# Will this change to a Trainium2 kernel pass its check?

The kernel runs 3 model parts in a row (fnetb, mingru, cerebras) on the 8 cores of one Trainium2 chip. It is written with Tile and Bass and kept as a source tree under src/, which a build step joins into one file. The check builds it, runs it in the instruction-level simulator with the race detector on, and compares the outputs with a reference. The source before the change passes.

## The change

~~~diff
--- a/src/common/stream.py
+++ b/src/common/stream.py
@@ -21,9 +21,13 @@
                 nc.sync.dma_start(out=dst, in_=src).then_inc(self.ring[slot], 16)
                 taken[slot] += 1
             done.update({(self.ring[i], 16 * n): [pairs[0][0].tensor.ap()] for i, n in enumerate(taken) if n})
+        self.wait(section)
+    def store(self, out, in_):
+        self.wait(self.env.nc.sync.dma_start(out=out, in_=in_).ins)
+    def wait(self, ins):
         if self.gate is not None:
             info = mybir.DependencyInfo(mybir.DependencyClass.Sync, mybir.DependencyReason.DATA)
-            tc.add_manual_dep(section, self.gate.ins.name, info, reason="the stream rests during a transfer")
+            self.env.tc.add_manual_dep(ins, self.gate.ins.name, info, reason="the stream rests during a transfer")
             self.gate = None
     @staticmethod
     def pieces(dst, src):
--- a/src/schedule.py
+++ b/src/schedule.py
@@ -14,7 +14,7 @@
         exchange.gather_dram(self.env, self.everyone[:, :, :], self.rows[:])
     def store(self):
         for here, there, p in ((EARLY, slice(0, 128), 16), (LATE, slice(128, 1024), 112)):
-            self.env.nc.sync.dma_start(out=self.out[there, :].rearrange("(r p) d -> r p d", p=p), in_=self.everyone[:, here, :])
+            self.env.stream.store(self.out[there, :].rearrange("(r p) d -> r p d", p=p), self.everyone[:, here, :])
 def run(env):
     with env.tc.manual_schedule():
         stages(env)
~~~

## Review

The diff moves the gate wait of src/common/stream.py into a helper and gives the output stores a path through it. This look reads the whole stream file: where is the gate set, what is the ring, and which instructions does the wait attach to?

~~~text
$ cat -n src/common/stream.py | sed -n '1,60p'
1	from concourse import mybir
2	DEPTH, PIECE = 8, 300 << 10
3	class Stream:
4	    def __init__(self, env):
5	        self.env, self.gate, self.count = env, None, 0
6	        self.ring = [env.tc.alloc_semaphore(f"stream{i}") for i in range(DEPTH)]
7	    def rest(self, arriving):
8	        one = arriving[0:1, 0:1] if len(arriving.shape) == 2 else arriving[0:1, 0, 0:1]
9	        self.gate = self.env.nc.gpsimd.tensor_copy(self.env.arena["k.mark"][:], one)
10	    def load(self, dst, src):
11	        self.loads([(dst, src)])
12	    def loads(self, pairs):
13	        pieces = [piece for dst, src in pairs for piece in self.pieces(dst, src)]
14	        nc, tc, done, taken = self.env.nc, self.env.tc, {}, [0] * DEPTH
15	        with tc.tile_critical(name=f"load{self.count}", done=done) as section:
16	            for dst, src in pieces:
17	                slot = self.count % DEPTH
18	                self.count += 1
19	                if taken[slot]:
20	                    nc.sync.wait_ge(self.ring[slot], 16 * taken[slot])
21	                nc.sync.dma_start(out=dst, in_=src).then_inc(self.ring[slot], 16)
22	                taken[slot] += 1
23	            done.update({(self.ring[i], 16 * n): [pairs[0][0].tensor.ap()] for i, n in enumerate(taken) if n})
24	        if self.gate is not None:
25	            info = mybir.DependencyInfo(mybir.DependencyClass.Sync, mybir.DependencyReason.DATA)
26	            tc.add_manual_dep(section, self.gate.ins.name, info, reason="the stream rests during a transfer")
27	            self.gate = None
28	    @staticmethod
29	    def pieces(dst, src):
30	        if len(dst.shape) == 2:
31	            return [(dst, src)]
32	        p, k, n = dst.shape
33	        step = max(1, PIECE // (p * n * 2))
34	        spans = [slice(i, min(i + step, k)) for i in range(0, k, step)]
35	        return [(dst[:, some, :], src[:, some, :]) for some in spans]
~~~

The gate is a gpsimd tensor_copy into k.mark made by rest (line 9); line 26 attached it to the next load section and line 27 then cleared it. Following rest, load, loads and store from this file: who calls them, and could the new store consume a gate that a later load needed?

~~~text
$ grep -rnE 'stream|\.rest\(|k\.mark|add_manual_dep|\.store\(' src
src/main.py:8:from src.common.stream import Stream
src/main.py:20:        env.stream = Stream(env)
src/schedule.py:41:    mingru.rest(env, lambda: (attend.clear_mask(env), c_load.qkv(env)))
src/common/stream.py:6:        self.ring = [env.tc.alloc_semaphore(f"stream{i}") for i in range(DEPTH)]
src/common/stream.py:9:        self.gate = self.env.nc.gpsimd.tensor_copy(self.env.arena["k.mark"][:], one)
src/common/stream.py:26:            tc.add_manual_dep(section, self.gate.ins.name, info, reason="the stream rests during a transfer")
src/common/consts.py:12:        Buf("k.mark", (1, 1), BF16),
src/common/env.py:4:        self.consts = self.stream = self.fill = None
src/fnetb/load.py:4:    a, ins, load = env.arena, env.ins, env.stream.load
src/fnetb/load.py:9:    env.stream.loads([(a["f.cs"][here, w, :], table[there, :]) for w, table in tables for here, there in own])
src/fnetb/load.py:14:    env.stream.loads([(a["f.xown"][here, :], ins["fnetb_x"][there, :]) for here, there in own])
src/fnetb/load.py:16:    a, ins, load = env.arena, env.ins, env.stream.load
src/mingru/flow.py:7:    env.stream.rest(env.arena["m.hT"][:])
src/mingru/flow.py:13:    env.stream.rest(flat[0])
src/mingru/flow.py:21:    env.stream.rest(env.arena["m.yall"][:])
src/mingru/load.py:4:        env.stream.load(env.arena[f"m.w{n}"][:], env.ins[f"mingru_w_{n}"].rearrange("(k p) c -> p k c", p=128))
src/mingru/load.py:6:    env.stream.load(env.arena["m.wo"][:], env.ins["mingru_w_o"].rearrange("(c p) d -> p c d", p=P))
src/mingru/load.py:8:    a, ins, load, n = env.arena, env.ins, env.stream.load, FF // CHUNKS
src/cerebras/flow.py:18:        out.store()
src/cerebras/dense.py:22:    env.stream.rest(a["c.oparts"][:])
src/cerebras/dense.py:35:    env.stream.rest(a["c.xall"][:])
src/cerebras/load.py:5:    env.stream.loads([(tile[w::run, :, :], src[w, :, :, :]) for w in range(run)])
src/cerebras/load.py:12:        env.stream.load(env.arena[f"c.w{n}"][:], env.ins[f"cerebras_w_{n}"].rearrange("(k p) c -> p k c", p=128))
src/cerebras/load.py:14:    env.stream.load(env.arena["c.wo"][:], env.ins["cerebras_w_o"].rearrange("(h p) d -> p h d", p=128))
src/cerebras/load.py:17:    env.stream.load(env.arena[f"c.w{n}"][:], src)
~~~

Alongside the callers, the second hunk of the diff lies in src/schedule.py. Which order do the stages, the last gather and the output stores have, and which memory do the stores read?

~~~text
$ cat -n src/schedule.py | sed -n '1,60p'
1	from src.cerebras import attend, flow as cerebras, keys, load as c_load
2	from src.common import exchange, pe
3	from src.common.arena import BF16, Ring
4	from src.common.fill import Fill, Wait
5	from src.common.rows import EARLY, LATE
6	from src.fnetb import flow as fnetb, load as f_load
7	from src.mingru import flow as mingru, load as m_load
8	CHAIN, KEYS = (0, 1, 2, 3), (6, 7)
9	class Rows:
10	    def __init__(self, env, i, rows):
11	        self.env, self.out, self.rows = env, env.outs[i], env.arena[rows]
12	        self.everyone = env.nc.dram_tensor(f"rows{i}", [8, 128, 768], BF16, addr_space="Shared")
13	    def share(self):
14	        exchange.gather_dram(self.env, self.everyone[:, :, :], self.rows[:])
15	    def store(self):
16	        for here, there, p in ((EARLY, slice(0, 128), 16), (LATE, slice(128, 1024), 112)):
17	            self.env.nc.sync.dma_start(out=self.out[there, :].rearrange("(r p) d -> r p d", p=p), in_=self.everyone[:, here, :])
18	def run(env):
19	    with env.tc.manual_schedule():
20	        stages(env)
21	def stages(env):
22	    a = env.arena
23	    env.fill = fill = Fill(lambda us: pe.keep_warm(env, 5, us))
24	    ring = Ring(a, KEYS)
25	    f_load.inputs(env)
26	    f_load.weights(env)
27	    m_load.gates(env)
28	    env.warm(8)
29	    m_load.out(env)
30	    m_load.mlp(env, 0, ("gate",))
31	    fnetb.run(env)
32	    mingru.share(env)
33	    env.warm(8)
34	    for h in range(3):
35	        c_load.keys(env, h)
36	        fill.add(keys.flip(env, h, ring))
37	    mingru.scan(env)
38	    outputs = [Rows(env, 0, "f.y"), Rows(env, 1, "m.y")]
39	    outputs[0].share()
40	    fill(9)
41	    mingru.rest(env, lambda: (attend.clear_mask(env), c_load.qkv(env)))
42	    fill(13)
43	    cerebras.chain(env, CHAIN, outputs)
~~~

The grep shows one store caller, src/cerebras/flow.py line 18, and five rest callers, among them lines 22 and 35 of src/cerebras/dense.py; schedule.py shows the stores reading the shared DRAM tensor of Rows. From line 18: what surrounds the stores in program order, and which rest comes before them?

~~~text
$ cat -n src/cerebras/flow.py | sed -n '1,50p'
1	from src.cerebras import attend, dense, load, qkv
2	def chain(env, banks, outputs):
3	    for h in range(3):
4	        load.values(env, h)
5	    load.out(env)
6	    load.dense(env, "up")
7	    qkv.inputs(env, banks)
8	    outputs[1].share()
9	    env.fill.drain()
10	    qkv.project(env, banks)
11	    attend.scores(env, banks)
12	    attend.values(env, banks)
13	    dense.project_out(env, banks)
14	    load.dense(env, "down")
15	    env.warm(5)
16	    dense.second_norm(env, banks)
17	    for out in outputs:
18	        out.store()
19	    env.warm(8)
20	    dense.flip(env, banks)
21	    dense.up(env, banks)
22	    dense.down(env, banks)
23	    env.warm(5)
24	    dense.finish(env, banks)
~~~

Still from the grep: src/cerebras/dense.py sets a gate on c.oparts at line 22 and on c.xall at line 35. What writes these two tiles, on which queues, and what follows each rest?

~~~text
$ cat -n src/cerebras/dense.py | sed -n '1,75p'
1	from concourse import mybir
2	from src.cerebras.config import EPS, KD, KF, NB, NH, THIRDS
3	from src.common import exchange, norm, pe, wide
4	from src.common.arena import Ring
5	ALU = mybir.AluOpType
6	ACT = mybir.ActivationFunctionType
7	def sums(env, parts, banks, bias, more=False):
8	    out = []
9	    for n, c in enumerate(THIRDS):
10	        bank = env.arena.bank(banks[n], (16, 512))
11	        env.consts.add_row(bank[:], bias, first=n * 512, start=True)
12	        env.nc.tensor.matmul(bank[:], env.consts.fold[0 : parts.shape[0], :], parts[:, c], start=False, stop=not more)
13	        out.append(bank)
14	    return out
15	def project_out(env, banks):
16	    a, nc = env.arena, env.nc
17	    for n, c in enumerate(THIRDS):
18	        bank = a.bank(banks[n], (NB, 512))
19	        pe.chain(env, bank[:], [(a["c.mixT"][:, h, :], a["c.wo"][:, h, c]) for h in range(NH)])
20	        (nc.vector.tensor_copy if n == 1 else nc.scalar.copy)(a["c.opart"][:, c], bank[:])
21	    exchange.swap_rows(env, a["c.oparts"][:], a["c.opart"][:])
22	    env.stream.rest(a["c.oparts"][:])
23	def second_norm(env, banks):
24	    a, nc, own, x = env.arena, env.nc, env.consts.own, env.arena["m.yall"]
25	    out = sums(env, a["c.oparts"], banks, "cerebras_b_o", more=True)
26	    for n, pieces in enumerate((((0, 512, 0),), ((0, 256, 512), (256, 512, 0)), ((0, 512, 256),))):
27	        for i, (lo, hi, skip) in enumerate(pieces):
28	            nc.tensor.matmul(out[n][:, lo:hi], own[:], x[:, skip : skip + hi - lo], start=False, stop=i == len(pieces) - 1)
29	    x2, xhat = a["c.x2"], a["c.xhat2"]
30	    for n, c in enumerate(THIRDS):
31	        (nc.vector.tensor_copy if n == 1 else nc.scalar.copy)(x2[:, c], out[n][:])
32	    mean, rstd = norm.mean_rstd(env, "c.n2", [x2[:, c] for c in THIRDS], EPS)
33	    nc.vector.tensor_scalar(xhat[:], x2[:], mean, rstd, ALU.subtract, ALU.mult)
34	    exchange.gather_rows(env, a["c.xall"][:], xhat[:], halves=2)
35	    env.stream.rest(a["c.xall"][:])
36	def flip(env, banks):
37	    a, col = env.arena, env.consts.col
38	    for k0 in range(0, KD, 6):
39	        bank = pe.flip(env, Ring(a, banks[2 + k0 // 6 :]), [a["c.xall"][:, k * 128 : (k + 1) * 128] for k in range(k0, k0 + 6)])
40	        for k in range(k0, k0 + 6):
41	            pe.scaled(env, a["c.h2T"][:, k, :], bank[:, k - k0, :], col("cerebras_g_m", k), col("cerebras_b_m", k), "act" if k % 2 else "dve")
42	def up(env, banks):
43	    a, nc, hid = env.arena, env.nc, env.arena["c.hid"]
44	    for n in range(2):
45	        cols = slice(n * 384, (n + 1) * 384)
46	        bank = wide.multiply(env, a.bank(banks[n], (128, 384)), a["c.h2T"], a["c.wup"], cols, ("cerebras_b_up",), n * 384)
47	        nc.scalar.activation(hid[:, cols], bank[:], ACT.Gelu_apprx_tanh)
48	    for n in range(2):
49	        bank = pe.flip(env, Ring(a, banks[2 + n :]), [hid[:, (3 * n + i) * 128 : (3 * n + i + 1) * 128] for i in range(3)])
50	        (nc.scalar.copy if n else nc.vector.tensor_copy)(a["c.hidT"][:, 3 * n : 3 * n + 3, :], bank[:])
51	def down(env, banks):
52	    a, nc = env.arena, env.nc
53	    for n, c in enumerate(THIRDS):
54	        bank = a.bank(banks[n], (128, 512))
55	        pe.chain(env, bank[:], [(a["c.hidT"][:, f, :], a["c.wdown"][:, f, c]) for f in range(KF)])
56	        (nc.vector.tensor_copy if n == 1 else nc.scalar.copy)(a["c.part"][:, c], bank[:])
57	    exchange.swap_rows(env, a["c.parts"][:], a["c.part"][:], halves=2)
58	def finish(env, banks):
59	    a, nc = env.arena, env.nc
60	    out = sums(env, a["c.parts"], banks, "cerebras_b_down")
61	    for n, c in enumerate(THIRDS):
62	        nc.vector.tensor_add(a["c.y"][:, c], out[n][:], a["c.x2"][:, c])
63	    exchange.gather_rows(env, a["c.yall"][:], a["c.y"][:], halves=2)
64	    nc.sync.dma_start(out=env.outs[2][:, :], in_=a["c.yall"][:])
~~~

schedule.py line 14 fills the shared rows through exchange.gather_dram, and the stores read them. What transfers does the exchange module define, and on which engines and semaphores do they run?

~~~text
$ grep -rnE '.*' src/common/exchange.py
1:CORES = [list(range(8))]
2:def send(env, dst, src, **pattern):
3:    tc, pool = env.tc, env.nc.gpsimd
4:    landed, left = (tc.alloc_semaphore(f"{kind}_{env.sends}", fresh=True) for kind in ("landed", "left"))
5:    with tc.tile_critical(name=f"send{env.sends}", done={(landed, 16): [dst.tensor.ap()], (left, pool.remote_dma_broadcast_local_sem_inc): [src.tensor.ap()]}):
6:        first = dict(bir_kernel_barrier=CORES) if env.sends == 0 else {}
7:        pool.remote_dma_broadcast_einops(dst, src, remote_sem=landed, local_sem=left, **first, **pattern)
8:    env.sends += 1
9:    env.arena.sent(dst, src)
10:def gather_rows(env, dst, src, halves=1):
11:    send(env, dst, src, repeat="R (h i) f -> S (h R i) f", sizes={"h": halves})
12:def swap_rows(env, dst, src, halves=1):
13:    send(env, dst, src, rearrange="R (h S i) f -> S (R h i) f", sizes={"h": halves})
14:def broadcast(env, dst, src, **pattern):
15:    tc, sent = env.tc, env.nc.gpsimd.remote_dma_broadcast_local_sem_inc
16:    with tc.collective(replica_groups=CORES, shared_outs=[dst], sems=2) as cc:
17:        landed, left = cc.sems[0], cc.sems[1]
18:        inc = cc.remote_dma_broadcast_einops(dst, src, remote_sem=landed, local_sem=left, **pattern)
19:        cc.wait_inc(left, sent, acquire_for_writing=[src])
20:        cc.wait_inc(landed, inc, acquire=[dst])
21:    env.arena.sent(dst, src)
22:def gather(env, dst, src):
23:    broadcast(env, dst, src, repeat="R p f -> S p R f")
24:def gather_dram(env, dst, src):
25:    broadcast(env, dst, src, repeat="R p f -> S R p f")
26:def swap(env, dst, src):
27:    broadcast(env, dst, src, rearrange="R p S f -> S p R f")
~~~

In dense.py line 35 sets a gate on c.xall after the gather_rows of line 34, and cerebras/flow.py line 18 issues the stores next, so the first store takes that gate; flow.py line 14 has already taken the gate of line 22. From the call in the diff: which objects does add_manual_dep accept, and where does the library handle it?

~~~text
$ grep -rnE 'def add_manual_dep|add_manual_dep\(|manual_dep|def tile_critical|def add_sync_dep|max_waits|MAX_WAIT|too many.*wait' lib/concourse
(library or docs, not printed)
~~~

The same dense.py lines leave open where the gate's copy, c.xall and the later tiles stand in memory. Following rest and c.xall: where are c.xall, c.yall and c.wdown placed?

~~~text
$ grep -rnE 'c\.xall|c\.yall|c\.wdown|c\.oparts|c\.parts|def sent|nc\.sync|\"f\.y\"|\"m\.y\"' src
src/schedule.py:17:            self.env.nc.sync.dma_start(out=self.out[there, :].rearrange("(r p) d -> r p d", p=p), in_=self.everyone[:, here, :])
src/schedule.py:38:    outputs = [Rows(env, 0, "f.y"), Rows(env, 1, "m.y")]
src/common/arena.py:54:    def sent(self, dst, src):
src/common/rehearse.py:64:    def sent(self, dst, src):
src/common/stream.py:20:                    nc.sync.wait_ge(self.ring[slot], 16 * taken[slot])
src/common/stream.py:21:                nc.sync.dma_start(out=dst, in_=src).then_inc(self.ring[slot], 16)
src/fnetb/plan.py:23:    Buf("f.y", (128, D), BF16),
src/fnetb/load.py:7:    own = rows.own(env.index(env.nc.sync))
src/mingru/flow.py:20:    exchange.gather_rows(env, env.arena["m.yall"][:], env.arena["m.y"][EARLY, :])
src/mingru/mlp.py:14:        nc.vector.tensor_add(x2[:, c], bank[:], a["f.y"][:, c])
src/mingru/mlp.py:37:        nc.vector.tensor_add(a["m.y"][:, c], out[n][:], a["m.x2"][:, c])
src/mingru/plan.py:22:    Buf("m.y", (128, D), BF16),
src/cerebras/plan.py:11:    Buf("c.wdown", (128, KF, D), BF16),
src/cerebras/plan.py:25:    Buf("c.oparts", (NB, D), BF16, pinned=True),
src/cerebras/plan.py:28:    Buf("c.xall", (128, D), BF16, pinned=True),
src/cerebras/plan.py:33:    Buf("c.parts", (128, D), BF16, pinned=True),
src/cerebras/plan.py:35:    Buf("c.yall", (128, D), BF16, pinned=True),
src/cerebras/dense.py:21:    exchange.swap_rows(env, a["c.oparts"][:], a["c.opart"][:])
src/cerebras/dense.py:22:    env.stream.rest(a["c.oparts"][:])
src/cerebras/dense.py:25:    out = sums(env, a["c.oparts"], banks, "cerebras_b_o", more=True)
src/cerebras/dense.py:34:    exchange.gather_rows(env, a["c.xall"][:], xhat[:], halves=2)
src/cerebras/dense.py:35:    env.stream.rest(a["c.xall"][:])
src/cerebras/dense.py:39:        bank = pe.flip(env, Ring(a, banks[2 + k0 // 6 :]), [a["c.xall"][:, k * 128 : (k + 1) * 128] for k in range(k0, k0 + 6)])
src/cerebras/dense.py:55:        pe.chain(env, bank[:], [(a["c.hidT"][:, f, :], a["c.wdown"][:, f, c]) for f in range(KF)])
src/cerebras/dense.py:57:    exchange.swap_rows(env, a["c.parts"][:], a["c.part"][:], halves=2)
src/cerebras/dense.py:60:    out = sums(env, a["c.parts"], banks, "cerebras_b_down")
src/cerebras/dense.py:63:    exchange.gather_rows(env, a["c.yall"][:], a["c.y"][:], halves=2)
src/cerebras/dense.py:64:    nc.sync.dma_start(out=env.outs[2][:, :], in_=a["c.yall"][:])
~~~

The grep pointed to lib/concourse/tile_rust.pyi line 675 for add_manual_dep, and to lib/concourse/open_sends.py lines 657 and 694 for a refusal about sends; the grep of src gave no placement for c.xall beyond pinned. Which arguments does add_manual_dep take, may it follow the instruction, and what does a Sync DATA dependency enforce?

~~~text
$ cat -n lib/concourse/tile_rust.pyi | sed -n '655,732p'
(library or docs, not printed)
~~~

The same grep pointed to lib/concourse/tile.py line 1696, where the library itself adds a manual dependency. Does it pass a bare instruction in the first place, as the new store does with the ins of a dma_start?

~~~text
$ cat -n lib/concourse/tile.py | sed -n '1680,1710p'
(library or docs, not printed)
~~~

The send of c.xall is traced before the gate; open_sends.py lines 657 and 694 were the places the grep gave. What does open_sends.py require of a send and its wait, and could the dependency of the store violate it?

~~~text
$ cat -n lib/concourse/open_sends.py | sed -n '635,710p'
(library or docs, not printed)
~~~

tile_rust.pyi lines 671 to 682 take an instruction first and a name second; with Sync the first waits until the named one finishes, apart from exceptions listed there. tile.py line 1697 passes an ins, there for a NoSync dependency. The open_sends.py lines concern ring resets. The earlier grep printed src/common/rehearse.py line 64 with its own sent: does the rehearsal support the ins and tc that the new store path uses?

~~~text
$ cat -n src/common/rehearse.py | sed -n '1,80p'
1	import math
2	import re
3	FOREVER = 1 << 30
4	class Stand:
5	    def __init__(self, name, shape, dtype):
6	        self.name, self.shape, self.dtype = name, tuple(shape), dtype
7	    def view(self, shape):
8	        return Stand(self.name, shape, self.dtype)
9	    def __getitem__(self, key):
10	        shape = []
11	        for i, n in enumerate(self.shape):
12	            k = key[i] if isinstance(key, tuple) and i < len(key) else key if i == 0 and not isinstance(key, tuple) else slice(None)
13	            if isinstance(k, slice):
14	                shape.append(len(range(*k.indices(n))))
15	            elif not isinstance(k, int):
16	                shape.append(k.size)
17	        return self.view(shape)
18	    def rearrange(self, pattern, **sizes):
19	        left, right = ([re.findall(r"\w+", g) for g in re.findall(r"\([^)]*\)|\w+", side)] for side in pattern.split("->"))
20	        for names, n in zip(left, self.shape):
21	            known = math.prod(sizes[x] for x in names if x in sizes)
22	            sizes.update({x: n // known for x in names if x not in sizes})
23	        return self.view([math.prod(sizes[x] for x in names) for names in right])
24	    @property
25	    def tensor(self):
26	        return self
27	    def ap(self):
28	        return self
29	    def free_size(self):
30	        return math.prod(self.shape[1:])
31	    def bitcast(self, dtype):
32	        return self
33	    def to_broadcast(self, shape):
34	        return self.view(shape)
35	    def unsqueeze(self, axis):
36	        return self.view([*self.shape[:axis], 1, *self.shape[axis:]])
37	class Silent:
38	    def __init__(self, notes):
39	        self.notes = notes
40	    def __getattr__(self, name):
41	        return self
42	    def __getitem__(self, key):
43	        return self
44	    def __call__(self, *args, **kwargs):
45	        self.notes.tick += 1
46	        for x in (*args, *kwargs.values()):
47	            for ap in x if isinstance(x, (list, tuple)) else (x,):
48	                if isinstance(ap, Stand):
49	                    self.notes.touch(ap.name)
50	        return self
51	    def __enter__(self):
52	        return self
53	    def __exit__(self, *_):
54	        return None
55	class Notes:
56	    def __init__(self, plan):
57	        self.plan, self.tick, self.span, self.sources = plan, 0, {}, {}
58	    def touch(self, name):
59	        if name in self.plan:
60	            first, _ = self.span.get(name, (self.tick, 0))
61	            self.span[name] = (0, FOREVER) if self.plan[name].pinned else (first, self.tick)
62	            if name in self.sources:
63	                self.touch(self.sources.pop(name))
64	    def sent(self, dst, src):
65	        self.sources[dst.name] = src.name
66	    def __getitem__(self, name):
67	        b = self.plan[name]
68	        return Stand(name, b.shape, b.dtype)
69	    def bank(self, i, shape, dtype=None):
70	        return Stand("bank", shape, dtype)
~~~

rehearse.py lines 37 to 54 answer the question: its Silent object returns itself for each attribute and call, so ins and add_manual_dep do not fail there. How stream is built in a rehearsal, the placement code of the arena and the internal lowering of the new wait were not read. Does the changed kernel pass the check?

## Verdict

1. The change: the output stores, two DMAs for each of two outputs, go through Stream.store, and wait adds a dependency if a gate is pending. dense.py line 35 sets a gate behind gather_rows of line 34; flow.py lines 16 to 18 put the stores next, so the first of the four DMAs takes it. The other three find None.
2. Lost gate of a load: load.dense "down" (flow.py line 14) takes the gate of dense.py line 22 before the stores, and flow.py shows no load after them. Closed.
3. Race on the shared rows: exchange.py lines 19 and 20 call wait_inc on left and on landed, and line 20 names dst in acquire. The stores keep the same dma_start operands, and the change only adds a wait. Closed as far as those lines reach.
4. Deadlock: sync now waits for the gpsimd copy, which reads c.xall after its send. The weight loads are earlier in flow.py; the sync work printed after the stores is the final output DMA, dense.py line 64. The send needs xhat2, computed on vector, and nothing in its printed inputs comes from the stores. No cycle is seen on one core or across cores.
5. Refusal: tile_rust.pyi lines 671 to 682 accept an instruction and a name, and the named one is a plain copy, not an excepted send. tile.py line 1697 passes an ins likewise, though with NoSync. The rehearsal tolerates the calls.
6. Open: arena placement and the lowering of the wait were not read; both likely hold. The heaviest risk, the cycle of step 4, comes out clear.

Forecast: passes.

## The check

~~~text
tile_stack_fnetb_mingru_cerebras.py: 35 modules, 1094 lines
Relative error of output 0 in the simulator: 2.734e-03
Relative error of output 1 in the simulator: 5.129e-03
Relative error of output 2 in the simulator: 6.326e-03
1 passed
~~~

## What the pass rests on

The check passed, so no refusal or race arose; the run does not show which wait mattered. exchange.py line 20 gives the landed wait an acquire of dst, which likely orders the store reads behind arrival. Who else calls the broadcast of exchange.py?

~~~text
$ grep -rnE 'exchange\.(gather|swap|broadcast)|gather_dram|broadcast\(' src
src/schedule.py:14:        exchange.gather_dram(self.env, self.everyone[:, :, :], self.rows[:])
src/common/rehearse.py:33:    def to_broadcast(self, shape):
src/common/exchange.py:14:def broadcast(env, dst, src, **pattern):
src/common/exchange.py:23:    broadcast(env, dst, src, repeat="R p f -> S p R f")
src/common/exchange.py:24:def gather_dram(env, dst, src):
src/common/exchange.py:25:    broadcast(env, dst, src, repeat="R p f -> S R p f")
src/common/exchange.py:27:    broadcast(env, dst, src, rearrange="R p S f -> S p R f")
src/common/pe.py:33:            env.nc.tensor.matmul(out[:], ident[:], ident[:].unsqueeze(1).to_broadcast([128, 4, 128]), start=True, stop=True)
src/mingru/flow.py:6:    exchange.gather(env, env.arena["m.hT"][:], env.arena["f.hT"][:].rearrange("p k t -> p (k t)"))
src/mingru/flow.py:12:    exchange.swap(env, *flat)
src/mingru/flow.py:20:    exchange.gather_rows(env, env.arena["m.yall"][:], env.arena["m.y"][EARLY, :])
src/cerebras/dense.py:21:    exchange.swap_rows(env, a["c.oparts"][:], a["c.opart"][:])
src/cerebras/dense.py:34:    exchange.gather_rows(env, a["c.xall"][:], xhat[:], halves=2)
src/cerebras/dense.py:57:    exchange.swap_rows(env, a["c.parts"][:], a["c.part"][:], halves=2)
src/cerebras/dense.py:63:    exchange.gather_rows(env, a["c.yall"][:], a["c.y"][:], halves=2)
src/cerebras/attend.py:12:    nc.vector.tensor_copy(twice[:].rearrange("b h u (p w) -> b h (u p) w", w=VRUN), p[:].unsqueeze(3).to_broadcast([NB, NH, 128, VRUN]))
~~~

The same line 20 rests on the meaning of wait_inc and its acquire argument. Where in the library file tile.py are wait_inc, acquire and shared_outs defined?

~~~text
$ grep -rnE 'def wait_inc|acquire_for_writing|shared_outs|acquire=' lib/concourse/tile.py
(library or docs, not printed)
~~~

Src-wide, gather_dram is called from schedule.py line 14 alone; the tile.py grep pointed to wait_inc at lines 727 to 801. The body of that function decides the patch: does it accept a wait without an acquire list, and what does it then order?

~~~text
$ cat -n lib/concourse/tile.py | sed -n '727,804p'
(library or docs, not printed)
~~~

tile.py lines 739 to 753 answer: what this core later reads or writes in a buffer named in acquire comes after the arrivals, and a wait that executes may go without a buffer. The patch names an unrelated buffer in place of the shared rows. With gather_dram called at schedule.py line 14 alone, does the race detector notice the stores without the arrival order, or does the added gate mask it?

The acquire of dst at exchange.py line 20 makes the stores of schedule.py wait until the rows of all cores have landed in the shared tensor. The patch lets the gather into DRAM name an unrelated tensor there; the other exchanges keep their order. The new gate waits for the gpsimd copy of c.xall, whose send is a different transfer with its own landed semaphore, so it should not replace this wait. The store of rows1 should then read bytes whose arrival nothing orders before it, a data race.

~~~diff
--- a/src/common/exchange.py
+++ b/src/common/exchange.py
@@ -17,7 +17,9 @@
         landed, left = cc.sems[0], cc.sems[1]
         inc = cc.remote_dma_broadcast_einops(dst, src, remote_sem=landed, local_sem=left, **pattern)
         cc.wait_inc(left, sent, acquire_for_writing=[src])
-        cc.wait_inc(landed, inc, acquire=[dst])
+        to_dram = "R p f -> S R p f" in pattern.values()
+        held = env.nc.dram_tensor(f"aside_{dst.tensor.name}", [8, 128, 768], dst.dtype, addr_space="Shared")[:, :, :] if to_dram else dst
+        cc.wait_inc(landed, inc, acquire=[held])
     env.arena.sent(dst, src)
 def gather(env, dst, src):
     broadcast(env, dst, src, repeat="R p f -> S p R f")
~~~

The build likely accepts the patch, and the race detector should stop the run with a RaceCondition on a shared rows tensor, read by a sync store while the remote write of a peer is unordered with it.

~~~text
tile_stack_fnetb_mingru_cerebras.py: 35 modules, 1096 lines
E   concourse.bass_interp.WorkerRaceCondition: Worker process crashed during simulation: 1 (exit code 1), 2 (exit code 1), 3 (exit code 1), 4 (exit code 1), 5 (exit code 1), 6 (exit code 1), 7 (exit code 1), 8 (exit code 1)
E   Worker 1 raised bass_rust.RaceCondition: Multi-core race on rows1: prior op issued by core 3, current op issued by core 0 (detected on core 0)
E   READ(rows1) without proper synchronization with prior op WRITE(rows1) that updates collective_6_88 to 4, but this READ only waited on collective_6_88 >= 0. The current op is SDMA packets on HWDGE queue of SP (qSPDynamicHW) engines 0,1,2,3,4,5,6,7 (#202 on engine 0).
E   Prior Instruction I-1994 :  PL RemoteDMABroadcastHostgenTriggerAnt wait:S[monotonic_255]>=R[Pool_monotonic_255_cnt] out=[dt.bfloat16@rows1_set:[[1, 1], [1, 786432]]] in=[dt.bfloat16@timed_kernel/m_y_1193_set:[[768, 128], [1, 768]]] contiguous_bytes=1536 remote_sem=117 remote_sem_name=collective_6_88 local_sem_update=SyncUpdate(sync_type='semaphore', id=118, ant_name='collective_7_88', update_mode='sem-add-imm', update_value=16, update_reg=None) src_stride_d=0 src_stride_i=262144 src_stride_j=0 dst_stride_s=196608 dst_stride_i=1536 dst_stride_j=0 dim_i=128 dim_j=1 dst_shared=True cce=0 cce_dtype=0 replica_group_size=8 port_peer_only=False  layer=timed_kernel
E   Current Instruction I-2598 :  SP DMACopy wait:S[DMAHW5_88]>=16 out=[dt.bfloat16@out_1_set:[[12288, 8], [1, 12288]]] in=[dt.bfloat16@rows1_set+86016:[[98304, 8], [1, 12288]]] queue=qSPDynamicHW mode=Copy oob_is_err=True cce_op=AluOpType.bypass single_packet=False ant_dge_precooked=False  update:S[DMAHW5_88]+=16 layer=timed_kernel
E   Prior WRITE AP: PhysicalAccessPattern(ap=[[768, 128], [1, 768]], offset=294912, dtype=dt.bfloat16, dynamic_ap_info=None, memref='rows1', memsetref='rows1_set', shape_register=None, bass_ap=None)
E   Current READ AP: PhysicalAccessPattern(ap=[[98304, 8], [1, 12288]], offset=86016, dtype=dt.bfloat16, dynamic_ap_info=None, memref='rows1', memsetref='rows1_set', shape_register=None, bass_ap=None)
E   Shadow view of prior WRITE:1506
E   Shadow view of current READ:1801
E   Prior Instruction Traceback:
E     File "test_sim_stack_fnetb_mingru_cerebras.py", line 1161, in test_tile_stack_fnetb_mingru_cerebras
E       _rtest()
E     File "test_sim_stack_fnetb_mingru_cerebras.py", line 867, in test_tile_stack_fnetb_mingru_cerebras
E       _ret = tile_stack_fnetb_mingru_cerebras_kernel(tc, ins, outs)
E     File "src/main.py:29, in tile_stack_fnetb_mingru_cerebras_kernel
E       play(common_env__Env(tc, nc, ins, outs, common_arena__Arena(nc, psum, base, plan, notes.span)))
E     File "src/main.py:22, in play
E       schedule__run(env)
E     File "src/schedule.py:20, in schedule__run
E       schedule__stages(env)
E     File "src/schedule.py:43, in schedule__stages
E       cerebras_flow__chain(env, schedule__CHAIN, outputs)
E     File "src/cerebras/flow.py:8, in cerebras_flow__chain
E       outputs[1].share()
E     File "src/schedule.py:14, in share
E       common_exchange__gather_dram(self.env, self.everyone[:, :, :], self.rows[:])
E     File "src/common/exchange.py:27, in common_exchange__gather_dram
E       common_exchange__broadcast(env, dst, src, repeat="R p f -> S R p f")
E     File "src/common/exchange.py:18, in common_exchange__broadcast
E       inc = cc.remote_dma_broadcast_einops(dst, src, remote_sem=landed, local_sem=left, **pattern)
E     File "concourse/tile.py", line 989, in remote_dma_broadcast_einops
E     File "concourse/bass.py", line 830, in remote_dma_broadcast_einops
E   Current Instruction Traceback:
E     File "test_sim_stack_fnetb_mingru_cerebras.py", line 1161, in test_tile_stack_fnetb_mingru_cerebras
E       _rtest()
E     File "test_sim_stack_fnetb_mingru_cerebras.py", line 867, in test_tile_stack_fnetb_mingru_cerebras
E       _ret = tile_stack_fnetb_mingru_cerebras_kernel(tc, ins, outs)
E     File "src/main.py:29, in tile_stack_fnetb_mingru_cerebras_kernel
...
E     File "src/common/stream.py:26, in store
E       self.wait(self.env.nc.sync.dma_start(out=out, in_=in_).ins)
E   caused by RuntimeError: in instruction I-2598: OpDebugInfo(OpDebugInfoData { op_name: None, tensorizer_id: None, filename: Some("tile_stack_fnetb_mingru_cerebras.py"), lineno: Some(361), bass_funcname: Some("common_stream__Stream.store"), kernel_name: Some("test_tile_stack_fnetb_mingru_cerebras:timed_kernel"), 
E   (The other workers' errors are in this exception's `raised`, and on stderr.)
1 failed
~~~

## Why

The change sends four output DMAs through Stream.store in src/common/stream.py. The first, on rows0, takes the gate set on c.xall at src/cerebras/dense.py line 35; the operands stay the same. The acquire of dst at src/common/exchange.py line 20 still orders the stores behind the peers' rows. With an unrelated tensor named there and the gate kept, the detector reported a RaceCondition on rows1: an SP DMA into out_1 that waited only on collective_6_88 >= 0, against a write issued by core 3. The runs do not isolate the gate's own effect.

To carry away: with the shared rows named in the acquire of their gather the output stores passed, before and after the change; with another tensor named there, a store's read of rows1 raced.

Read before the verdict: src/common/stream.py:1-60, src/schedule.py:1-60, src/cerebras/flow.py:1-50, src/cerebras/dense.py:1-75, lib/concourse/tile_rust.pyi:655-732, lib/concourse/tile.py:1680-1710, lib/concourse/open_sends.py:635-710, src/common/rehearse.py:1-80.
